# Will this change to a Trainium2 kernel pass its check?

The kernel runs 4 model parts in a row (deberta, vae, musicgen, opt350) on the 8 cores of one Trainium2 chip. It is written with Tile and Bass and kept as a source tree under src/, which a build step joins into one file. The check builds it, runs it in the instruction-level simulator with the race detector on, and compares the outputs with a reference. The source before the change passes.

## The change

~~~diff
--- a/src/deberta/attention.py
+++ b/src/deberta/attention.py
@@ -6,111 +6,143 @@
 LOWEST = -3.0e38
 UNITS = 5 * HEADS
 EARLY = 3
-V_AT = (0, 64, 192)
-def attend(k, d):
-    nc, arena = k.nc, k.arena
-    at = {name: {} for name in ("score", "top", "neg", "exp", "turn_a", "turn_b", "keep_a", "keep_b", "mix", "out")}
-    def score(u):
+STEPS = ("score", "top", "neg", "exp", "turn_a", "turn_b", "keep_a", "keep_b", "mix", "out", "turn_out", "send")
+class Attention:
+    def __init__(self, k, d, s):
+        self.k, self.d, self.nc, self.arena = k, d, k.nc, k.arena
+        self.pe, self.act, self.dve, self.pool = s.pe, s.act, s.dve, s.pool
+        self.window = s.dma["window"]
+        self.at = {name: {} for name in STEPS}
+    def scores(self, u):
+        return self.arena.bank(3 * (u % 2), 3)
+    def score(self, u):
         h, i = divmod(u, 5)
         p0 = 64 * (h % 2)
-        qT, kT = d.qT[h // 2][p0:p0 + 64, 128 * i:128 * i + 128], d.kT[h // 2][p0:p0 + 64, :]
+        qT, kT = self.d.qT[h // 2][p0:p0 + 64, 128 * i:128 * i + 128], self.d.kT[h // 2][p0:p0 + 64, :]
         if u > 1:
-            pe.after(dve, at["top"][u - 2])
+            self.pe.after(self.dve, self.at["top"][u - 2])
         if u > 5:
-            pe.after(dve, at["out"][u - 6])
-        ps = arena.bank(3 * (u % 2), 3)
+            self.pe.after(self.dve, self.at["out"][u - 6])
         for c0, c1 in ((0, 512), (512, 1024), (1024, 1280)):
-            mm = nc.tensor.matmul(ps[:, c0:c1], qT, kT[:, c0:c1], start=True, stop=True)
-        at["score"][u] = pe.up(mm)
-    def top(u):
+            mm = self.nc.tensor.matmul(self.scores(u)[:, c0:c1], qT, kT[:, c0:c1], start=True, stop=True)
+        self.at["score"][u] = self.pe.up(mm)
+    def top(self, u):
+        d, (h, i) = self.d, divmod(u, 5)
+        self.dve.after(self.pe, self.at["mix"][u - 4] if u > 3 else self.at["score"][u])
+        if u > 1:
+            self.dve.after(self.act, self.at["exp"][u - 2])
+        if u == 10:
+            self.dve.after(self.window)
+        win = d.win[h % 2][0][:] if i == 0 else d.win[h % 2][1][:, 1024 - 256 * i:1024 - 256 * i + TOKENS]
+        self.at["top"][u] = self.dve.up(self.nc.vector.tensor_tensor_reduce(
+            d.s[u % 2][:], self.scores(u)[:, 0:TOKENS], win, 1.0, LOWEST, ALU.add, ALU.max, d.small[:, u, 0:1]))
+    def negate(self, u):
+        small = self.d.small
+        self.pool.after(self.dve, self.at["top"][u])
+        self.at["neg"][u] = self.pool.up(self.nc.gpsimd.tensor_scalar(small[:, u, 1:2], small[:, u, 0:1], -1.0, None, ALU.mult))
+    def exp(self, u):
+        d = self.d
+        self.act.after(self.pool, self.at["neg"][u])
+        if u > 1:
+            self.act.after(self.pe, self.at["turn_b"][u - 2])
+        self.at["exp"][u] = self.act.up(self.nc.scalar.activation(
+            d.p[u % 2][:], d.s[u % 2][:], ACT.Exp, bias=d.small[:, u, 1:2], accum_out=d.small[:, u, 2:3]))
+    def turned(self, bank, n):
+        return self.arena.bank_bf(bank)[:, 0:128 * n].rearrange("p (a t) -> p a t", t=128)
+    def turn(self, u):
+        if u < UNITS:
+            self.pe.after(self.act, self.at["exp"][u])
+        if u > 0:
+            self.pe.after(self.dve, max(self.at["keep_a"].get(u - 1, 0), self.at["send"].get(u - 4, 0)))
+        if u < UNITS:
+            self.turn_blocks(u, "turn_a", self.turned(6, EARLY), 0)
+        if u >= 8:
+            self.turn_out(u - 3)
+        if u < UNITS:
+            if u > 0:
+                self.pe.after(self.act, self.at["keep_b"][u - 1])
+            self.turn_blocks(u, "turn_b", self.turned(7, 10 - EARLY), EARLY)
+    def turn_blocks(self, u, name, ps, first):
+        for r in range(ps.shape[1]):
+            block = self.d.p[u % 2][:, 128 * (first + r):128 * (first + r) + 128]
+            mm = self.nc.tensor.transpose(ps[:, r, :], block, self.k.consts.eye[:])
+        self.at[name][u] = self.pe.up(mm)
+    def turn_out(self, u):
         h, i = divmod(u, 5)
-        dve.after(pe, at["mix"][u - 4] if u > 3 else at["score"][u])
+        c0, p0 = (0, 0) if h == 1 else (128, 64)
+        self.pe.after(self.dve, self.at["out"][u])
+        ps = self.arena.bank_bf(6)[p0:128, 512:640]
+        self.at["turn_out"][u] = self.pe.up(self.nc.tensor.transpose(ps, self.d.mix[:, i, c0:c0 + 128 - p0], self.k.consts.eye[:]))
+    def keep_a(self, u):
+        self.dve.after(self.pe, self.at["turn_a"][u])
         if u > 1:
-            dve.after(act, at["exp"][u - 2])
-        if u == 10:
-            dve.after(window)
-        win = d.win[h % 2][0][:] if i == 0 else d.win[h % 2][1][:, 1024 - 256 * i:1024 - 256 * i + TOKENS]
-        at["top"][u] = dve.up(nc.vector.tensor_tensor_reduce(
-            d.s[u % 2][:], arena.bank(3 * (u % 2), 3)[:, 0:TOKENS], win, 1.0, LOWEST, ALU.add, ALU.max, d.small[:, u, 0:1]))
-    def negate(u):
-        pool.after(dve, at["top"][u])
-        at["neg"][u] = pool.up(nc.gpsimd.tensor_scalar(d.small[:, u, 1:2], d.small[:, u, 0:1], -1.0, None, ALU.mult))
-    def exp(u):
-        act.after(pool, at["neg"][u])
+            self.dve.after(self.pe, self.at["mix"][u - 2])
+        self.at["keep_a"][u] = self.dve.up(self.nc.vector.tensor_copy(self.d.pT[u % 2][:, 0:EARLY, :], self.turned(6, EARLY)))
+    def keep_b(self, u):
+        self.act.after(self.pe, self.at["turn_b"][u])
         if u > 1:
-            act.after(pe, at["turn_b"][u - 2])
-        at["exp"][u] = act.up(nc.scalar.activation(d.p[u % 2][:], d.s[u % 2][:], ACT.Exp, bias=d.small[:, u, 1:2]))
-    def turned(bank, n):
-        return arena.bank_bf(bank)[:, 0:128 * n].rearrange("p (a t) -> p a t", t=128)
-    def turn(u):
-        pe.after(act, at["exp"][u])
-        for name, bank, r0, r1 in (("a", 6, 0, EARLY), ("b", 7, EARLY, 10)):
-            if u > 0:
-                pe.after(dve if name == "a" else act, at["keep_" + name][u - 1])
-            ps = turned(bank, r1 - r0)
-            for r in range(r0, r1):
-                mm = nc.tensor.transpose(ps[:, r - r0, :], d.p[u % 2][:, 128 * r:128 * r + 128], k.consts.eye[:])
-            at["turn_" + name][u] = pe.up(mm)
-    def keep_a(u):
-        dve.after(pe, at["turn_a"][u])
-        if u > 1:
-            dve.after(pe, at["mix"][u - 2])
-        at["keep_a"][u] = dve.up(nc.vector.tensor_copy(d.pT[u % 2][:, 0:EARLY, :], turned(6, EARLY)))
-    def keep_b(u):
-        act.after(pe, at["turn_b"][u])
-        if u > 1:
-            act.after(pe, at["mix"][u - 2])
-        at["keep_b"][u] = act.up(nc.scalar.copy(d.pT[u % 2][:, EARLY:10, :], turned(7, 10 - EARLY)))
-    def mix(u):
-        h, c = u // 5, V_AT[u // 5]
-        pe.after(dve, at["keep_a"][u])
-        pe.after(act, at["keep_b"][u])
-        if u > 1:
-            pe.after(dve, at["out"][u - 2])
-        ps = arena.bank(3 * (u % 2) + 2)[:, 256:384]
+            self.act.after(self.pe, self.at["mix"][u - 2])
+        self.at["keep_b"][u] = self.act.up(self.nc.scalar.copy(self.d.pT[u % 2][:, EARLY:10, :], self.turned(7, 10 - EARLY)))
+    def mix(self, u):
+        d, h = self.d, u // 5
+        self.pe.after(self.dve, self.at["keep_a"][u])
+        self.pe.after(self.act, self.at["keep_b"][u])
+        if u > 3:
+            self.pe.after(self.dve, self.at["out"][u - 4])
         for r in range(10):
-            mm = nc.tensor.matmul(ps, d.v[:, r, c:c + 128], d.pT[u % 2][:, r, :], start=r == 0, stop=r == 9)
-        at["mix"][u] = pe.up(mm)
-    def out(u):
+            mm = self.nc.tensor.matmul(self.mixed(u), d.pT[u % 2][:, r, :], d.v[:, r, 64 * h:64 * h + 64], start=r == 0, stop=r == 9)
+        self.at["mix"][u] = self.pe.up(mm)
+    def mixed(self, u):
+        return self.scores(u)[:, TOKENS:TOKENS + 64]
+    def out(self, u):
+        d, (h, i) = self.d, divmod(u, 5)
+        inv = d.small[:, u, 3:4]
+        self.dve.after(self.act, self.at["exp"][u])
+        self.dve.up(self.nc.vector.reciprocal(inv, d.small[:, u, 2:3]))
+        self.dve.after(self.pe, self.at["mix"][u])
+        self.dve.after(self.dve)
+        self.at["out"][u] = self.dve.up(self.nc.vector.tensor_scalar(d.mix[:, i, 64 * h:64 * h + 64], self.mixed(u), inv, None, ALU.mult))
+    def send(self, u):
         h, i = divmod(u, 5)
-        rows, sums = (slice(0, 64), slice(64, 128)) if h == 0 else (slice(64, 128), slice(0, 64))
-        ps = backwards(arena.bank(3 * (u % 2) + 2)[:, 256:384])
-        to = (d.mixA if h < 2 else d.mixB)[rows]
+        rows = slice(0, 128) if h == 1 else slice(64, 128)
+        ps = backwards(self.arena.bank_bf(6)[rows, 512:640])
+        to = (self.d.mixA if h == 1 else self.d.mixB)[rows]
         to, q = (to[:, :, 0:16], 16) if i == 0 else (to[:, 2 * i - 2:2 * i, 16:80], 64)
-        dve.after(pe, at["mix"][u])
-        inv, view = d.inv[rows, u % 2, :], ps.rearrange("p (s q) -> p s q", q=q)
-        dve.up(nc.vector.reciprocal(inv, ps[sums]))
-        dve.after(dve)
-        at["out"][u] = dve.up(nc.vector.tensor_tensor(to, view[rows], inv.rearrange("p (s q) -> p s q", q=q), ALU.mult))
+        self.dve.after(self.pe, self.at["turn_out"][u])
+        self.at["send"][u] = self.dve.up(self.nc.vector.tensor_copy(to, ps.rearrange("p (s q) -> p s q", q=q)))
+def attend(k, d):
     with k.sections.open("d_attend", dma=("window",)) as s:
-        pe, act, dve, pool, window = s.pe, s.act, s.dve, s.pool, s.dma["window"]
-        score(0)
-        for tick in range(UNITS + 4):
-            if tick + 1 < UNITS:
-                score(tick + 1)
-            if tick < UNITS:
-                top(tick)
-                negate(tick)
-            if 1 <= tick < UNITS + 1:
-                exp(tick - 1)
+        a = Attention(k, d, s)
+        a.score(0)
+        for tick in range(UNITS + 5):
+            live = lambda back: 0 <= tick - back < UNITS
+            if live(-1):
+                a.score(tick + 1)
+            if live(0):
+                a.top(tick)
+                a.negate(tick)
+            if live(1):
+                a.exp(tick - 1)
             if tick == 5:
-                nc.sync.wait_ge(dve.sem, at["top"][4])
+                k.nc.sync.wait_ge(s.dve.sem, a.at["top"][4])
                 for dma in load_window(k, d, 2):
-                    window.up(dma, 16)
-            if 2 <= tick < UNITS + 2:
-                turn(tick - 2)
-            if 4 <= tick:
-                out(tick - 4)
-            if 2 <= tick < UNITS + 2:
-                keep_a(tick - 2)
-                keep_b(tick - 2)
-            if 3 <= tick < UNITS + 3:
-                mix(tick - 3)
-            if tick == 13:
-                dve.last(d.mixA)
-        dve.last(d.mixB, *d.s, *d.pT, d.small, d.inv, arena.psum, *d.win[0], *d.win[1])
-        act.last(*d.s, *d.p, *d.pT, d.small, arena.psum)
-        pool.last(d.small)
-        pe.last(*d.qT, *d.kT, *d.p, *d.pT, d.v, arena.psum, k.consts.eye)
-        window.last(*d.win[0])
+                    a.window.up(dma, 16)
+            if tick >= 2:
+                a.turn(tick - 2)
+            if live(4):
+                a.out(tick - 4)
+            if live(2):
+                a.keep_a(tick - 2)
+                a.keep_b(tick - 2)
+            if live(5) and tick - 5 >= 5:
+                a.send(tick - 5)
+            if live(3):
+                a.mix(tick - 3)
+            if tick == 14:
+                s.dve.last(d.mixA)
+        s.dve.last(d.mixB, d.mix, *d.s, *d.pT, d.small, k.arena.psum, *d.win[0], *d.win[1])
+        s.act.last(*d.s, *d.p, *d.pT, d.small, k.arena.psum)
+        s.pool.last(d.small)
+        s.pe.last(*d.qT, *d.kT, *d.p, *d.pT, d.v, d.mix, k.arena.psum, k.consts.eye)
+        a.window.last(*d.win[0])
 
--- a/src/deberta/plan.py
+++ b/src/deberta/plan.py
@@ -17,8 +17,9 @@
         self.kT = [at(f"d_kT{i}", [128, TOKENS], BF, o + 2_560 * i) for i in range(2)]
         o += 5_120
         self.qT = [at(f"d_qT{i}", [128, QUERIES], BF, o + 1_280 * i) for i in range(2)]
-        self.v = at("d_v", [128, TOKENS // 128, 320], BF, o + 2_560)
-        o += 8_960
+        self.v = at("d_v", [128, TOKENS // 128, 192], BF, o + 2_560)
+        self.mix = at("d_mix", [128, 5, 192], BF, o + 6_400)
+        o += 8_320
         self.win = [(at(f"d_winA{i}", [128, TOKENS], BF, o + 6_656 * i), at(f"d_winB{i}", [128, 2048], BF, o + 6_656 * i + 2_560)) for i in range(2)]
         o += 13_312
         self.pT = [at(f"d_pT{i}", [128, 10, 128], BF, o + 2_560 * i) for i in range(2)]
@@ -31,8 +32,7 @@
         o += 5_120
         self.small = at("d_small", [128, 15, 4], F32, o)
         self.b_v = at("d_bv", [128, 192], BF, o + 256)
-        self.inv = at("d_inv", [128, 2, 128], F32, o + 640)
-        o += 1_664
+        o += 640
         self.w_oA = at("d_w_oA", [128, 4, KB * 128], BF, o)
         self.w_oB = at("d_w_oB", [128, 2, KB * 128], BF, o + 6_144)
         o += 9_216
--- a/src/deberta/qkv.py
+++ b/src/deberta/qkv.py
@@ -6,8 +6,6 @@
     nc, bank = k.nc, k.arena.bank
     w_q, w_k, w_v = d.w_qkv
     n = 0
-    nc.gpsimd.memset(d.v[:, :, 64:128], 1.0)
-    nc.gpsimd.memset(d.v[:, :, 192:256], 1.0)
     for half, width in ((0, 128), (1, 64)):
         for c0, c1 in ((0, 512), (512, 1024), (1024, 1280)):
             ps = bank(n % 8)[0:width, 0:c1 - c0]
@@ -25,7 +23,5 @@
         ps = bank(n % 8)[:, 0:192]
         n += 1
         accumulate(nc, ps, [(d.xT[:, a, 128 * i:128 * i + 128], w_v[:, a, :]) for a in range(KB)])
-        heads = lambda t: t.rearrange("p (h e) -> p h e", e=64)
-        out = d.v[:, i, :].rearrange("p (h e) -> p h e", e=64)[:, 0:5:2, :]
-        nc.vector.tensor_tensor(out, heads(ps), heads(d.b_v[:]), ALU.add)
+        nc.vector.tensor_tensor(d.v[:, i, :], ps, d.b_v[:], ALU.add)
 
~~~

## Review

The change rewrites attention.py so that sums come from accum_out and mix is transposed through PSUM bank 6. How is the original attention.py laid out, and which imports and helpers stand at its head?

~~~text
$ cat -n src/deberta/attention.py | sed -n '1,80p'
1	from concourse import mybir
2	from src.common.gemm import backwards
3	from src.deberta.config import HEADS, TOKENS
4	from src.deberta.load import load_window
5	ALU, ACT = mybir.AluOpType, mybir.ActivationFunctionType
6	LOWEST = -3.0e38
7	UNITS = 5 * HEADS
8	EARLY = 3
9	V_AT = (0, 64, 192)
10	def attend(k, d):
11	    nc, arena = k.nc, k.arena
12	    at = {name: {} for name in ("score", "top", "neg", "exp", "turn_a", "turn_b", "keep_a", "keep_b", "mix", "out")}
13	    def score(u):
14	        h, i = divmod(u, 5)
15	        p0 = 64 * (h % 2)
16	        qT, kT = d.qT[h // 2][p0:p0 + 64, 128 * i:128 * i + 128], d.kT[h // 2][p0:p0 + 64, :]
17	        if u > 1:
18	            pe.after(dve, at["top"][u - 2])
19	        if u > 5:
20	            pe.after(dve, at["out"][u - 6])
21	        ps = arena.bank(3 * (u % 2), 3)
22	        for c0, c1 in ((0, 512), (512, 1024), (1024, 1280)):
23	            mm = nc.tensor.matmul(ps[:, c0:c1], qT, kT[:, c0:c1], start=True, stop=True)
24	        at["score"][u] = pe.up(mm)
25	    def top(u):
26	        h, i = divmod(u, 5)
27	        dve.after(pe, at["mix"][u - 4] if u > 3 else at["score"][u])
28	        if u > 1:
29	            dve.after(act, at["exp"][u - 2])
30	        if u == 10:
31	            dve.after(window)
32	        win = d.win[h % 2][0][:] if i == 0 else d.win[h % 2][1][:, 1024 - 256 * i:1024 - 256 * i + TOKENS]
33	        at["top"][u] = dve.up(nc.vector.tensor_tensor_reduce(
34	            d.s[u % 2][:], arena.bank(3 * (u % 2), 3)[:, 0:TOKENS], win, 1.0, LOWEST, ALU.add, ALU.max, d.small[:, u, 0:1]))
35	    def negate(u):
36	        pool.after(dve, at["top"][u])
37	        at["neg"][u] = pool.up(nc.gpsimd.tensor_scalar(d.small[:, u, 1:2], d.small[:, u, 0:1], -1.0, None, ALU.mult))
38	    def exp(u):
39	        act.after(pool, at["neg"][u])
40	        if u > 1:
41	            act.after(pe, at["turn_b"][u - 2])
42	        at["exp"][u] = act.up(nc.scalar.activation(d.p[u % 2][:], d.s[u % 2][:], ACT.Exp, bias=d.small[:, u, 1:2]))
43	    def turned(bank, n):
44	        return arena.bank_bf(bank)[:, 0:128 * n].rearrange("p (a t) -> p a t", t=128)
45	    def turn(u):
46	        pe.after(act, at["exp"][u])
47	        for name, bank, r0, r1 in (("a", 6, 0, EARLY), ("b", 7, EARLY, 10)):
48	            if u > 0:
49	                pe.after(dve if name == "a" else act, at["keep_" + name][u - 1])
50	            ps = turned(bank, r1 - r0)
51	            for r in range(r0, r1):
52	                mm = nc.tensor.transpose(ps[:, r - r0, :], d.p[u % 2][:, 128 * r:128 * r + 128], k.consts.eye[:])
53	            at["turn_" + name][u] = pe.up(mm)
54	    def keep_a(u):
55	        dve.after(pe, at["turn_a"][u])
56	        if u > 1:
57	            dve.after(pe, at["mix"][u - 2])
58	        at["keep_a"][u] = dve.up(nc.vector.tensor_copy(d.pT[u % 2][:, 0:EARLY, :], turned(6, EARLY)))
59	    def keep_b(u):
60	        act.after(pe, at["turn_b"][u])
61	        if u > 1:
62	            act.after(pe, at["mix"][u - 2])
63	        at["keep_b"][u] = act.up(nc.scalar.copy(d.pT[u % 2][:, EARLY:10, :], turned(7, 10 - EARLY)))
64	    def mix(u):
65	        h, c = u // 5, V_AT[u // 5]
66	        pe.after(dve, at["keep_a"][u])
67	        pe.after(act, at["keep_b"][u])
68	        if u > 1:
69	            pe.after(dve, at["out"][u - 2])
70	        ps = arena.bank(3 * (u % 2) + 2)[:, 256:384]
71	        for r in range(10):
72	            mm = nc.tensor.matmul(ps, d.v[:, r, c:c + 128], d.pT[u % 2][:, r, :], start=r == 0, stop=r == 9)
73	        at["mix"][u] = pe.up(mm)
74	    def out(u):
75	        h, i = divmod(u, 5)
76	        rows, sums = (slice(0, 64), slice(64, 128)) if h == 0 else (slice(64, 128), slice(0, 64))
77	        ps = backwards(arena.bank(3 * (u % 2) + 2)[:, 256:384])
78	        to = (d.mixA if h < 2 else d.mixB)[rows]
79	        to, q = (to[:, :, 0:16], 16) if i == 0 else (to[:, 2 * i - 2:2 * i, 16:80], 64)
80	        dve.after(pe, at["mix"][u])
~~~

The lines show score in three banks per unit, mix at columns 256:384 of the third bank, and top waiting for mix[u-4]. Hazards: d.mix bytes in plan.py, mix waiting for out[u-4] for a region reused every two units, and bank 6 shared by turn_a, turn_out, keep_a and send. Which bytes do the tiles of plan.py occupy?

~~~text
$ cat -n src/deberta/plan.py | sed -n '1,60p'
1	from src.common.arena import BF, F32
2	from src.common.map import DEBERTA_DOWN, DEBERTA_TOKENS, DEBERTA_UP
3	from src.deberta.config import HALF, HB, KB, MINE, QUERIES, TOKENS
4	class Plan:
5	    def __init__(self, arena):
6	        at = arena.place
7	        self.w_up = at("d_w_up", [128, KB, HB * 128], BF, DEBERTA_UP)
8	        self.w_down = at("d_w_down", [128, HB, KB * 128], BF, DEBERTA_DOWN)
9	        o = DEBERTA_TOKENS
10	        self.xT = at("d_xT", [128, KB, TOKENS], BF, o)
11	        self.x = at("d_x", [128, TOKENS // 128, KB * 128], BF, o + 15_360)
12	        self.s = [at(f"d_s{i}", [128, TOKENS], F32, o + 15_360 + 5_120 * i) for i in range(2)]
13	        self.p = [at(f"d_p{i}", [128, TOKENS], BF, o + 25_600 + 2_560 * i) for i in range(2)]
14	        o += 30_720
15	        self.w_qkv = [at(f"d_w_{n}", [128, KB, 192], BF, o + 2_304 * i) for i, n in enumerate("qkv")]
16	        o += 6_912
17	        self.kT = [at(f"d_kT{i}", [128, TOKENS], BF, o + 2_560 * i) for i in range(2)]
18	        o += 5_120
19	        self.qT = [at(f"d_qT{i}", [128, QUERIES], BF, o + 1_280 * i) for i in range(2)]
20	        self.v = at("d_v", [128, TOKENS // 128, 320], BF, o + 2_560)
21	        o += 8_960
22	        self.win = [(at(f"d_winA{i}", [128, TOKENS], BF, o + 6_656 * i), at(f"d_winB{i}", [128, 2048], BF, o + 6_656 * i + 2_560)) for i in range(2)]
23	        o += 13_312
24	        self.pT = [at(f"d_pT{i}", [128, 10, 128], BF, o + 2_560 * i) for i in range(2)]
25	        self.xqT = at("d_xqT", [128, KB, QUERIES], BF, o)
26	        o += 7_680
27	        self.mixA = at("d_mixA", [128, 8, HALF], BF, o)
28	        self.mixB = at("d_mixB", [128, 8, HALF], BF, o + 1_280)
29	        self.gotA = at("d_gotA", [128, 8, HALF], BF, o + 2_560)
30	        self.gotB = at("d_gotB", [128, 8, HALF], BF, o + 3_840)
31	        o += 5_120
32	        self.small = at("d_small", [128, 15, 4], F32, o)
33	        self.b_v = at("d_bv", [128, 192], BF, o + 256)
34	        self.inv = at("d_inv", [128, 2, 128], F32, o + 640)
35	        o += 1_664
36	        self.w_oA = at("d_w_oA", [128, 4, KB * 128], BF, o)
37	        self.w_oB = at("d_w_oB", [128, 2, KB * 128], BF, o + 6_144)
38	        o += 9_216
39	        self.xoT = at("d_xoT", [128, KB, MINE], BF, o)
40	        self.end = o + 1_920
41	        o = DEBERTA_TOKENS
42	        self.z = at("d_z", [128, KB, MINE], F32, o)
43	        self.work = at("d_work", [128, KB, MINE], F32, o + 3_840)
44	        self.x1 = at("d_x1", [128, KB, MINE], F32, o + 7_680)
45	        self.sq = at("d_sq", [128, KB, MINE], BF, o + 11_520)
46	        self.x1b = at("d_x1b", [128, KB, MINE], BF, o + 13_440)
47	        o += 15_360
48	        self.hid = at("d_hid", [128, HB, MINE], BF, o)
49	        self.stat = at("d_stat", [128, MINE], F32, o + 7_680)
50	        self.y0T = at("d_y0T", [128, KB, MINE], BF, o + 8_320)
51	        self.y0 = at("d_y0", [HALF, 2, KB * 128], BF, o + 10_240)
~~~

The lines read so far end at line 80 of attention.py, in the middle of out. A further hazard is section-end releases that now omit or include d.mix. What do the remaining lines release, and in which tick order are the steps emitted?

~~~text
$ cat -n src/deberta/attention.py | sed -n '80,120p'
80	        dve.after(pe, at["mix"][u])
81	        inv, view = d.inv[rows, u % 2, :], ps.rearrange("p (s q) -> p s q", q=q)
82	        dve.up(nc.vector.reciprocal(inv, ps[sums]))
83	        dve.after(dve)
84	        at["out"][u] = dve.up(nc.vector.tensor_tensor(to, view[rows], inv.rearrange("p (s q) -> p s q", q=q), ALU.mult))
85	    with k.sections.open("d_attend", dma=("window",)) as s:
86	        pe, act, dve, pool, window = s.pe, s.act, s.dve, s.pool, s.dma["window"]
87	        score(0)
88	        for tick in range(UNITS + 4):
89	            if tick + 1 < UNITS:
90	                score(tick + 1)
91	            if tick < UNITS:
92	                top(tick)
93	                negate(tick)
94	            if 1 <= tick < UNITS + 1:
95	                exp(tick - 1)
96	            if tick == 5:
97	                nc.sync.wait_ge(dve.sem, at["top"][4])
98	                for dma in load_window(k, d, 2):
99	                    window.up(dma, 16)
100	            if 2 <= tick < UNITS + 2:
101	                turn(tick - 2)
102	            if 4 <= tick:
103	                out(tick - 4)
104	            if 2 <= tick < UNITS + 2:
105	                keep_a(tick - 2)
106	                keep_b(tick - 2)
107	            if 3 <= tick < UNITS + 3:
108	                mix(tick - 3)
109	            if tick == 13:
110	                dve.last(d.mixA)
111	        dve.last(d.mixB, *d.s, *d.pT, d.small, d.inv, arena.psum, *d.win[0], *d.win[1])
112	        act.last(*d.s, *d.p, *d.pT, d.small, arena.psum)
113	        pool.last(d.small)
114	        pe.last(*d.qT, *d.kT, *d.p, *d.pT, d.v, arena.psum, k.consts.eye)
115	        window.last(*d.win[0])
~~~

The plan puts d_v at o+2560 after d_qT and d_small, d_bv and d_inv in 1,664 bytes; the change shrinks both regions. What address does place give a tile, and what dtype and width has bank_bf?

~~~text
$ cat -n src/common/arena.py | sed -n '1,60p'
1	from concourse import mybir
2	BF, F32 = mybir.dt.bfloat16, mybir.dt.float32
3	SIZE = 212_736
4	BANK = 512
5	class Arena:
6	    def __init__(self, tc, stack):
7	        self.nc = tc.nc
8	        self.base = -(-self.nc.sbuf_base // 64) * 64
9	        slack = self.base - self.nc.sbuf_base
10	        stack.enter_context(self.nc.sbuf_tensor("arena", [128, SIZE + slack], mybir.dt.uint8))
11	        self.psum = stack.enter_context(self.nc.psum_tensor("psum", [128, 8 * BANK], F32))
12	    def place(self, name, shape, dtype, offset):
13	        width = mybir.dt.size(dtype) if hasattr(mybir.dt, "size") else {BF: 2, F32: 4}[dtype]
14	        for n in shape[1:]:
15	            width *= n
16	        assert offset % 32 == 0 and 0 <= offset and offset + width <= SIZE, (name, offset, width)
17	        return self.nc.alloc_sbuf_tensor_at(name, shape, dtype, offset=self.base + offset)
18	    def bank(self, i, n=1):
19	        return self.psum[:, i * BANK:(i + n) * BANK]
20	    def bank_bf(self, i, n=1):
21	        return self.bank(i, n).bitcast(BF)
~~~

arena.py showed one psum tensor of eight banks of 512 F32 columns, so bank 6 holds 1024 bf16 columns: turn_a takes 0:384, turn_out 512:640. The psum layout leaves bank 6 shared by keep_a reads on DVE and turn_out writes on PE, with keep_a waiting for turn_a[u] and, from u = 2 on, mix[u-2]. Which library lines treat a PSUM bank or zero region as one unit in race or memory tracking?

~~~text
$ grep -rnE 'psum.*bank|bank.*psum|PSUM_BANK|zero_region|bank_size|2048|2KB|2 KiB' lib/concourse
(library or docs, not printed)
~~~

The hazard stands: turn_out writes bank 6 while keep_a may read it. The library grep listed nothing in the interpreter about a bank rule. Which interpreter lines report races or PSUM conflicts?

~~~text
$ grep -rnE '[Cc]ollision|[Cc]ollide|same bank|race_det|RaceDet|psum_bank|1004|has_written|zero region' lib/concourse/bass_interp.py
(library or docs, not printed)
~~~

bass_interp.py showed that races are judged by a RaceDetector imported from race_detector, with no bank rule among the lines printed. Does race_detector.py treat banks specially?

~~~text
$ grep -rnE '[Pp][Ss][Uu][Mm]|[Bb]ank' lib/concourse/race_detector.py
(library or docs, not printed)
~~~

race_detector.py exports a PsumBankConflict type at line 12, so a bank rule exists in the Rust part. Where is this type declared?

~~~text
$ grep -rnE 'PsumBankConflict|psum_bank_conflict|bank_conflict|bank conflict' lib/concourse
(library or docs, not printed)
~~~

race_detector.pyi line 44 declares PsumBankConflict. Do the docs say how the race detector or simulator treats such a conflict?

~~~text
$ grep -rnE '[Rr]ace.?detector.*([Bb]ank|PSUM)|([Bb]ank|PSUM).*[Rr]ace.?detector|PsumBankConflict|[Ss]imulator.*(bank|collision)|interp.*(bank|collision)' docs
(library or docs, not printed)
~~~

02-psum.md line 206 says the simulator's detector raises PsumBankConflict for unordered accesses of two engines to one bank and quadrant, whatever the bytes. What do the stub lines say about it?

~~~text
$ cat -n lib/concourse/race_detector.pyi | sed -n '1,80p'
(library or docs, not printed)
~~~

One case in the stub is that of two engines left unordered in one bank and 32-partition quadrant, where a read counts too and byte overlap does not matter. Line 206 of 02-psum.md was cut off in the printed output. Hazard: the turn_out and keep_a pair in bank 6 could fall under an exception. Does the rest of that line exempt any pair, for example transposes or accesses that do not meet in time?

~~~text
$ cat -n docs/trainium-docs/memories/02-psum.md | sed -n '206,214p'
(library or docs, not printed)
~~~

02-psum.md line 206 exempts no pair. Worked order, ticks 10 to 16: turn_a, turn_out, turn_b on PE, while keep_a on DVE waits for turn_a and an older mix. Does the check report this bank 6 pair?

## Verdict

1. The change takes row sums from accum_out, puts queries on the partitions of mix, and transposes d.mix through columns 512:640 of bank 6, beside turn_a's 0:384.
2. Memory: d_v takes 3,840 bytes from o+2560 and ends at 6,400, where d_mix starts; d_mix's 1,920 bytes end at 8,320. d_bv ends at 640. These close.
3. mix waits for out[u-4], though its columns repeat every two units; out(u-2) precedes keep_a(u) on DVE, and mix waits for keep_a[u]. Closed. d.mix is listed in last by DVE and PE.
4. Columns 512:640 of bank 6: turn waits for send[u-4] before turn_out(u-3). Closed.
5. Bank 6 before: turn_a wrote, keep_a waited for turn_a[u], and the next turn_a waited for keep_a. PE and DVE never held it unordered.
6. Now, from turn(8) at tick 10, PE issues turn_a(8), then turn_out(5). keep_a(8) on DVE waits for turn_a[8] and mix[6], both ahead of turn_out(5) on PE; turn_out(5) waits for out[5], ahead of keep_a(8) on DVE. Nothing orders the two.
7. 02-psum.md line 206 and race_detector.pyi line 44: unordered accesses of two engines to one bank and quadrant raise PsumBankConflict whatever the bytes; both touch partitions 64:128 at least. This weighs most and fires: a data race.
8. Still open: what accum_out does with old content, and the 64-row transpose at partition 64.

Forecast: data race.

## The check

~~~text
tile_stack_deberta_vae_musicgen_opt350.py: 36 modules, 1225 lines
E   concourse.bass_interp.WorkerRaceCondition: Worker process crashed during simulation: 1 (exit code 1), 2 (exit code 1), 3 (exit code 1), 4 (exit code 1), 5 (exit code 1), 6 (exit code 1), 7 (exit code 1), 8 (exit code 1)
E   Worker 1 raised bass_rust.PsumBankConflict: PSUM bank conflict (core 0): DVE READ(psum) and the earlier PE WRITE(psum) both use PSUM bank 6, partitions 0-31, and nothing orders them: the earlier instruction is PE instruction #558 and engine DVE is only synchronized with PE instructions through #557. Two engines may not access one 2048-byte PSUM bank within the same 32-partition quadrant at the same time, reads included and whether or not their bytes overlap (here partitions 0-127 on PE and 0-127 on DVE): the bank is one single-ported RAM per partition and the hardware does not arbitrate. On trn2 the NEFF runs to completion and NRT reports TRAINIUM_NC_ERROR_TYPE_PSUM_COLLISION (NRT_EXEC_COMPLETED_WITH_ERR, code 1004), a colliding read can return corrupted data and a colliding Activation or DVE write is mostly dropped; measured for every pairing of a PE write, an Activation read or write and a DVE read or write in one block, clean across quadrants and across banks. Order the two with a semaphore wait, or put them on different banks. (neuron-cc's scheduler fences such pairs, in a pa
E   Prior Instruction I-962 :  PE Matmult wait:S[step_vector_0]>=29 out=[dt.bfloat16@psum_set+6656:[[8192, 128], [1, 128]]] in=[dt.bfloat16@timed_kernel/eye_95_set:[[128, 128], [1, 128]], dt.bfloat16@timed_kernel/d_mix_121_set:[[960, 128], [1, 128]]] start_tensor_calc=True stop_tensor_calc=True is_transpose=True tile_size=(128, 128) tile_position=(0, 0)  update:S[step_tensor_0]++1 layer=timed_kernel
E   Current Instruction I-978 : DVE TensorCopy wait:S[step_tensor_0]>=34 out=[dt.bfloat16@timed_kernel/d_pT0_126_set:[[1280, 128], [1, 384]]] in=[dt.bfloat16@psum_set+6144:[[8192, 128], [1, 384]]]  update:S[step_vector_0]++1 layer=timed_kernel
E   Prior WRITE AP: PhysicalAccessPattern(ap=[[8192, 128], [1, 128]], offset=6656, dtype=dt.bfloat16, dynamic_ap_info=None, memref='psum', memsetref='psum_set', shape_register=None, bass_ap=None)
E   Current READ AP: PhysicalAccessPattern(ap=[[8192, 128], [1, 384]], offset=6144, dtype=dt.bfloat16, dynamic_ap_info=None, memref='psum', memsetref='psum_set', shape_register=None, bass_ap=None)
E   Prior Instruction Traceback:
E     File "test_sim_stack_deberta_vae_musicgen_opt350.py", line 1161, in test_tile_stack_deberta_vae_musicgen_opt350
E       _rtest()
E     File "test_sim_stack_deberta_vae_musicgen_opt350.py", line 867, in test_tile_stack_deberta_vae_musicgen_opt350
E       _ret = tile_stack_deberta_vae_musicgen_opt350_kernel(tc, ins, outs)
E     File "src/main.py:8, in tile_stack_deberta_vae_musicgen_opt350_kernel
E       schedule__run(tc, ins, outs)
E     File "src/schedule.py:52, in schedule__run
E       deberta_layer__run(k, d)
E     File "src/deberta/layer.py:14, in deberta_layer__run
E       deberta_attention__attend(k, d)
E     File "src/deberta/attention.py:131, in deberta_attention__attend
E       a.turn(tick - 2)
E     File "src/deberta/attention.py:60, in turn
E       self.turn_out(u - 3)
E     File "src/deberta/attention.py:75, in turn_out
E       self.at["turn_out"][u] = self.pe.up(self.nc.tensor.transpose(ps, self.d.mix[:, i, c0:c0 + 128 - p0], self.k.consts.eye[:]))
E   Current Instruction Traceback:
E     File "test_sim_stack_deberta_vae_musicgen_opt350.py", line 1161, in test_tile_stack_deberta_vae_musicgen_opt350
E       _rtest()
E     File "test_sim_stack_deberta_vae_musicgen_opt350.py", line 867, in test_tile_stack_deberta_vae_musicgen_opt350
E       _ret = tile_stack_deberta_vae_musicgen_opt350_kernel(tc, ins, outs)
E     File "src/main.py:8, in tile_stack_deberta_vae_musicgen_opt350_kernel
E       schedule__run(tc, ins, outs)
E     File "src/schedule.py:52, in schedule__run
E       deberta_layer__run(k, d)
E     File "src/deberta/layer.py:14, in deberta_layer__run
E       deberta_attention__attend(k, d)
E     File "src/deberta/attention.py:135, in deberta_attention__attend
E       a.keep_a(tick - 2)
E     File "src/deberta/attention.py:80, in keep_a
E       self.at["keep_a"][u] = self.dve.up(self.nc.vector.tensor_copy(self.d.pT[u % 2][:, 0:deberta_attention__EARLY, :], self.turned(6, deberta_attention__EARLY)))
E   (The other workers' errors are in this exception's `raised`, and on stderr.)
1 failed
~~~

## Finding the cause

The check reports the named bank 6 pair: PE instruction #558, the turn_out transpose, against the DVE copy of keep_a, which waits for step_tensor_0 at 34. Which lines of the changed attention.py write or read bank 6 and set or use the turn_a, turn_out, keep_a and send counts?

~~~text
$ grep -rnE 'turn_a|turn_out|keep_a|send|turned\(6|bank_bf\(6\)' src/deberta/attention.py
9:STEPS = ("score", "top", "neg", "exp", "turn_a", "turn_b", "keep_a", "keep_b", "mix", "out", "turn_out", "send")
56:            self.pe.after(self.dve, max(self.at["keep_a"].get(u - 1, 0), self.at["send"].get(u - 4, 0)))
58:            self.turn_blocks(u, "turn_a", self.turned(6, EARLY), 0)
60:            self.turn_out(u - 3)
70:    def turn_out(self, u):
74:        ps = self.arena.bank_bf(6)[p0:128, 512:640]
75:        self.at["turn_out"][u] = self.pe.up(self.nc.tensor.transpose(ps, self.d.mix[:, i, c0:c0 + 128 - p0], self.k.consts.eye[:]))
76:    def keep_a(self, u):
77:        self.dve.after(self.pe, self.at["turn_a"][u])
80:        self.at["keep_a"][u] = self.dve.up(self.nc.vector.tensor_copy(self.d.pT[u % 2][:, 0:EARLY, :], self.turned(6, EARLY)))
88:        self.pe.after(self.dve, self.at["keep_a"][u])
105:    def send(self, u):
108:        ps = backwards(self.arena.bank_bf(6)[rows, 512:640])
111:        self.dve.after(self.pe, self.at["turn_out"][u])
112:        self.at["send"][u] = self.dve.up(self.nc.vector.tensor_copy(to, ps.rearrange("p (s q) -> p s q", q=q)))
135:                a.keep_a(tick - 2)
138:                a.send(tick - 5)
~~~

What accum_out does with old content stays open. A second failure could hide behind the bank conflict. What do the engine pages say about accum_out?

~~~text
$ grep -rnE 'accum_out|acc_flags|accumulat.*[Aa]ctivation|[Aa]ctivation.*accumulat' docs/trainium-docs/engines
(library or docs, not printed)
~~~

Line 77 makes keep_a wait for turn_a, while line 60 puts turn_out behind it on PE. The docs grep pointed to 02-vector-engine.md line 341, where, in a section on Vector instructions, an accum_out call runs as two instructions. Does other code in src/ use accum_out?

~~~text
$ grep -rnE accum_out src
src/opt350/attention.py:36:    nc.scalar.activation(o.p[:], scores, ACT.Exp, bias=neg, scale=SCALE, accum_out=total)
src/deberta/attention.py:49:            d.p[u % 2][:], d.s[u % 2][:], ACT.Exp, bias=d.small[:, u, 1:2], accum_out=d.small[:, u, 2:3]))
src/musicgen/attention.py:31:        nc.scalar.activation(m.p[:, h, :], m.s[:, h, :], ACT.Exp, bias=neg, scale=SCALE, accum_out=total)
src/common/softmax.py:8:    nc.scalar.activation(p, scores, ACT.Exp, bias=neg, scale=scale, accum_out=total)
~~~

Four lines in src/ use accum_out; those at opt350, musicgen and softmax stood there in the version that passed. keep_a in lines 76 to 80 is the reader to order. Does a wait for the later count in line 77 let the check pass?

The message names PSUM bank 6: PE instruction #558, the transpose of line 75 called by turn at line 60, and the DVE copy of line 80, which is synchronized with PE through #557 alone. At tick 10, turn(8) issues turn_a(8), then turn_out(5), whose columns 512:640 lie in the bank that holds turn_a's columns 0:384. keep_a(8) follows on DVE, and line 77 waits for turn_a[8], the count just before turn_out[5]. The old code had no write to bank 6 between turn_a and keep_a; the change added line 60. Line 56 orders turn's next writes to bank 6 behind keep_a[u-1] and send[u-4], so the opposite direction is guarded. The missing wait is keep_a's, for turn_out[u-3].

~~~diff
--- a/src/deberta/attention.py
+++ b/src/deberta/attention.py
@@ -74,7 +74,7 @@
         ps = self.arena.bank_bf(6)[p0:128, 512:640]
         self.at["turn_out"][u] = self.pe.up(self.nc.tensor.transpose(ps, self.d.mix[:, i, c0:c0 + 128 - p0], self.k.consts.eye[:]))
     def keep_a(self, u):
-        self.dve.after(self.pe, self.at["turn_a"][u])
+        self.dve.after(self.pe, max(self.at["turn_a"][u], self.at["turn_out"].get(u - 3, 0)))
         if u > 1:
             self.dve.after(self.pe, self.at["mix"][u - 2])
         self.at["keep_a"][u] = self.dve.up(self.nc.vector.tensor_copy(self.d.pT[u % 2][:, 0:EARLY, :], self.turned(6, EARLY)))
~~~

The check likely passes: keep_a(u) now starts after turn_out(u-3), which waits for out[u-3] of the tick before, so no cycle arises. If it fails, the likely place is the accum_out count or the transpose into partitions 64:128.

~~~text
tile_stack_deberta_vae_musicgen_opt350.py: 36 modules, 1225 lines
Relative error of output 0 in the simulator: 2.747e-03
Relative error of output 1 in the simulator: 3.647e-03
Relative error of output 2 in the simulator: 4.579e-03
Relative error of output 3 in the simulator: 8.920e-03
1 passed
~~~

## Why

In src/deberta/attention.py, for u = 8 to 14, the change lets turn issue turn_out(u-3) on PE right after turn_a(u). turn_out writes columns 512:640 of PSUM bank 6; keep_a(u) on DVE reads columns 0:384 of that bank. The highest PE count keep_a waited for was turn_a[u], one increment before turn_out's. The run raised PsumBankConflict: DVE was synchronized with PE only through #557, and the transpose was #558. The patch changed line 77 alone, to wait for the larger of the two counts, and the check passed, so the runs isolate the missing wait. In the source before the change and in the version that passed, keep_a waited for a PE count covering the last bank 6 write issued before it; in the version that failed, that count fell one write short from u = 8 on.

Read before the verdict: src/deberta/attention.py:1-80, src/deberta/plan.py:1-60, src/deberta/attention.py:80-120, src/common/arena.py:1-60, lib/concourse/race_detector.pyi:1-80, docs/trainium-docs/memories/02-psum.md:206-214.
